# Will this change to a Trainium2 kernel pass its check?

The kernel runs 3 model parts in a row (electra, cnx2, lstm) on the 8 cores of one Trainium2 chip. It is written with Tile and Bass and kept as a source tree under src/, which a build step joins into one file. The check builds it, runs it in the instruction-level simulator with the race detector on, and compares the outputs with a reference. The source before the change passes.

## The change

~~~diff
--- a/src/cnx2/ffn.py
+++ b/src/cnx2/ffn.py
@@ -1,15 +1,12 @@
 from concourse import mybir
 from concourse.alu_op_type import AluOpType as Op
 from src.cnx2.config import COL, HK, KT, MT, OWN, PAD, POS, WIN
-from src.common.pe import zero
 from src.common.views import windows
 Act = mybir.ActivationFunctionType
 UP = ((3, 0), (3, 1), (0, 0))
 def up(env, s, b):
     nc, a, pe, act, dve = env.nc, env.arena, s.pe, s.act, s.dve
-    s.need(nc.tensor, f"c_wup{b}", "ones", "zeros")
-    for k in range(KT if b == 0 else 0):
-        zero(env, s.take((k // 2, k % 2)))
+    s.need(nc.tensor, f"c_wup{b}")
     ps = [s.take(bank)[:, PAD:PAD + POS] for bank in UP]
     hall = [a[f"c_hall{h}"][:].rearrange("p r (k t) -> p r k t", k=HK) for h in range(2)]
     def part(m, h):
--- a/src/cnx2/layer.py
+++ b/src/cnx2/layer.py
@@ -1,6 +1,7 @@
 from src.cnx2 import conv, ffn, finish, prepare, response
 from src.common.exchange import Mail
-from src.common.pe import spin
+from src.common.pe import linger, spin
+BANKS = tuple((k // 2, k % 2) for k in range(6))
 def run(env, s, loads, work):
     h_mail, y_mail = ([Mail(env, f"c_{n}{h}", renew=h == 1) for h in range(2)] for n in "hy")
     z_mail = Mail(env, "c_z", renew=True)
@@ -19,9 +20,13 @@
         if b == 0:
             prepare.diagonals(env, s, 1, 0, 3)
         pause(3 * b, h_mail[1])
-        spin(env, s, (1, 0), 3)
+        first, then = (BANKS[0:3], BANKS[3:6]) if b == 0 else (BANKS[2:3], ())
+        for bank in first:
+            spin(env, s, bank, 1)
         s.need(env.nc.tensor, f"c_wup{b}")
-        spin(env, s, (1, 0), 2)
+        for bank in then:
+            spin(env, s, bank, 1)
+        linger(env, s, (1, 0), (h_mail[0].sent, h_mail[0].sent.n), 1)
         ffn.up(env, s, b)
         response.share(env, s, b, z_mail)
         pause(3 * b + 1, z_mail)
@@ -35,7 +40,8 @@
         pause(3 * b + 2, y_mail[1])
         if b == 0:
             prepare.diagonals(env, s, 1, 5, 7)
-        spin(env, s, (3, 1), 3)
+        spin(env, s, (3, 1), 3 if b == 0 else 1)
+        linger(env, s, (3, 1), (y_mail[0].sent, y_mail[0].sent.n), 1)
         finish.add(env, s, b == 1)
     for h in range(2):
         s.need(env.nc.gpsimd, f"c_y1{h}")
--- a/src/common/pe.py
+++ b/src/common/pe.py
@@ -1,11 +1,11 @@
-def zero(env, bank):
-    a = env.arena
-    return env.nc.tensor.matmul(bank, lhsT=a["ones"][:], rhs=a["zeros"][:], start=True, stop=True)
 def spin(env, s, bank, n):
     a, ps = env.arena, s.take(bank)
     for _ in range(n):
         for j in range(4):
             env.nc.tensor.matmul(ps[32 * j:32 * j + 32, :], lhsT=a["ones"][:, 0:32], rhs=a["zeros"][:], start=True, stop=True)
+def linger(env, s, bank, sent, n):
+    sent[0].hold(env.nc.tensor, sent[1])
+    spin(env, s, bank, n)
 def transpose(env, out, src, ident):
     return env.nc.tensor.matmul(out, lhsT=src, rhs=ident, start=True, stop=True)
 
--- a/src/electra/rows.py
+++ b/src/electra/rows.py
@@ -3,7 +3,7 @@
 from src.cnx2 import prepare
 from src.common import columns, norm
 from src.common.constants import edge_masks
-from src.common.pe import spin
+from src.common.pe import linger, spin
 from src.electra.config import D, EPS, HEADS, KEEP
 Act = mybir.ActivationFunctionType
 HALF = D // 2
@@ -53,6 +53,7 @@
         cols = slice(HALF * half, HALF * half + HALF)
         nc.tensor.matmul(bank[half], lhsT=a["ident"][0:KEEP, 0:KEEP], rhs=a["e_res"][:, cols], start=True, stop=False)
         nc.tensor.matmul(bank[half], lhsT=a["ones"][0:1, 0:KEEP], rhs=a["e_rows"][0:1, 0, cols], start=False, stop=False)
+    linger(env, s, (3, 1), s.board["e_mix_sent"][0], 3)
     s.need(nc.tensor, "e_mixR")
     for half in range(2):
         for h in range(HEADS):
--- /dev/null
+++ b/src/lstm/last.py
@@ -0,0 +1,110 @@
+from concourse import mybir
+from concourse.alu_op_type import AluOpType as Op
+from src.common.exchange import Mail
+from src.common.pe import linger, transpose
+from src.lstm.config import SLOTS, UNITS
+from src.lstm.post import HALF, Post
+Act = mybir.ActivationFunctionType
+BLOCK = 64
+class Last(Post):
+    banks = {"project": (0, 0), "flip": (0, 1), "up": (0, 0), "turn": ((1, 1), (0, 1), (1, 1)), "down": ((3, 0), (2, 0), (2, 1)), "total": ((3, 1), (0, 0))}
+    root = "act"
+    def __init__(self, *args):
+        super().__init__(*args)
+        self.second = Mail(self.env, "l_x2")
+    def share_x(self):
+        a, env, r, i = self.a, self.env, self.r, self.ring
+        x, xT = self.X(), a["l_xT"][:, i, :, :].rearrange("p h r -> p (h r)")
+        half = lambda mail, h: mail.send(env, x[:, 6 * h:6 * h + 6, :], xT[:, r * h:r * h + r], "repeat", "R (k q) f -> S (q R) k f", k=6, q=16)
+        self.need(self.nc.gpsimd, "xT", "st")
+        half(self.x_mail, 0)
+        m = self.x_mail.send(env, a["l_stall"][0:r, i, :, :], a["l_st"][0:r, i, :], "repeat", "R p f -> S p R f")
+        self.note("x", (self.x_mail.arrived, m))
+        self.note("x_sent", (self.x_mail.sent, self.x_mail.sent.n))
+        self.note("xb", (self.second.arrived, half(self.second, 1)))
+    def up(self, first, end):
+        a, nc, s, bank, x = self.a, self.nc, self.s, self.banks["up"], self.X()
+        if first == 0:
+            self.scale()
+            linger(self.env, s, (1, 0), s.board[f"x_sent{self.g}"][0], 2)
+        else:
+            self.need(nc.tensor, "xb")
+        self.need(nc.tensor, "x")
+        ps = (s.take(bank) if first == 0 else a.banks[bank[0]][:, bank[1], :])[0:self.r, 0:384]
+        for k in range(first, end):
+            mm = nc.tensor.matmul(ps, lhsT=x[:, k, :], rhs=a["l_wmup"][:, k, :], start=k == 0, stop=k == SLOTS - 1)
+        if end == SLOTS:
+            self.note("up", (s.pe, s.pe(mm)))
+            s.done(s.pe, s.pe.n, "l_X", "l_wmup")
+    def finish(self):
+        a, nc, s, r, i = self.a, self.nc, self.s, self.r, self.ring
+        ps, mv = a.banks[self.banks["up"][0]][0:r, self.banks["up"][1], :], a["l_mv"][0:r, i, :]
+        cols = [slice(128 * m, 128 * m + 128) for m in range(3)]
+        self.need(nc.vector, "up", "scale")
+        self.before("turned", nc.vector, 2)
+        self.before("hid_read", nc.scalar, 2)
+        for e in (nc.scalar, nc.vector):
+            self.before("p_sent", e, 2)
+        s.need(nc.vector, "l_sums")
+        z = []
+        for c in cols:
+            zf = s.dve(nc.vector.scalar_tensor_tensor(out=a["l_zf"][0:r, c], in0=a["l_sums"][0:r, c], scalar=mv[:, 0:1], in1=ps[:, c], op0=Op.mult, op1=Op.add))
+            s.dve.hold(nc.vector, zf)
+            z.append(s.dve(nc.vector.tensor_scalar_mul(a["l_z"][0:r, i, c], a["l_zf"][0:r, c], mv[:, 2:3])))
+        s.give(self.banks["up"], s.dve, zf)
+        hid = [self.hidden(m, cols[m], z[m]) for m in range(2)]
+        self.env.stream.hold(nc.tensor, "l_wmdown")
+        banks = [s.take(bank)[0:r, :] for bank in self.banks["down"]]
+        for m in range(3):
+            if m == 1:
+                hid.append(self.hidden(2, cols[2], z[2]))
+            s.act.hold(nc.tensor, hid[m])
+            w = a["l_wmdown"][:, m, :].rearrange("p (s n f) -> p n s f", s=8, n=3)
+            for n in range(3):
+                mm = nc.tensor.matmul(banks[n].rearrange("p (s f) -> p s f", s=8), lhsT=a["l_hid"][:, i, m, 0:r], rhs=w[:, n], start=m == 0, stop=m == 2)
+                if m == 2:
+                    self.leave(n, banks[n], s.pe(mm))
+        s.done(s.pe, s.pe.n, "l_hid", "l_wmdown", "l_z", "ident")
+        s.done(s.act, s.act.n, "l_hid", "l_bmup", "l_psend")
+        s.done(s.dve, s.dve.n, "l_z", "l_zf", "l_mv", "l_sums", "l_psend")
+    def hidden(self, m, cols, z):
+        a, nc, s, r, bank = self.a, self.nc, self.s, self.r, self.banks["turn"][m]
+        ps = s.take(bank)[:, 0:r]
+        s.dve.hold(nc.tensor, z)
+        s.pe.hold(nc.scalar, s.pe(transpose(self.env, ps, a["l_z"][0:r, self.ring, cols], a["ident"][0:r, 0:r])))
+        s.need(nc.scalar, "l_bmup")
+        h = s.act(nc.scalar.activation(a["l_hid"][:, self.ring, m, 0:r], ps, Act.Relu, bias=a["l_bmup"][:, m:m + 1]))
+        s.give(bank, s.act, h)
+        return h
+    def leave(self, n, ps, mark):
+        a, nc, s, r = self.a, self.nc, self.s, self.r
+        out = a["l_psend"][0:r, self.ring, 512 * n:512 * n + 512]
+        if n == 1:
+            s.pe.hold(nc.scalar, mark)
+            line, m = s.act, s.act(nc.scalar.activation(out, ps, Act.Copy))
+        else:
+            s.pe.hold(nc.vector, mark)
+            line, m = s.dve, s.dve(nc.vector.tensor_copy(out=out, in_=ps))
+        s.give(self.banks["down"][n], line, m)
+        line.hold(nc.gpsimd, m)
+        dst = a["l_precv"][0:r, self.g, :, BLOCK * n:BLOCK * n + BLOCK]
+        self.note("precv", (self.p_mail.arrived, self.p_mail.send(self.env, dst, out, "rearrange", "R p (S f) -> S p R f")))
+    def total(self):
+        a, nc, s, g, r = self.a, self.nc, self.s, self.g, self.r
+        linger(self.env, s, (1, 0), (self.p_mail.sent, self.p_mail.sent.n), 1)
+        self.need(nc.tensor, "precv")
+        self.before("o_sent", nc.vector, 2)
+        for h, bank in enumerate(self.banks["total"]):
+            c = slice(HALF * h, HALF * h + HALF)
+            ps = s.take(bank)[0:r, 0:HALF]
+            self.bias(ps, "l_bmd", c)
+            for k in range(8):
+                mm = nc.tensor.matmul(ps, lhsT=a["ident"][0:r, 0:r], rhs=a["l_precv"][0:r, g, k, c], start=False, stop=k == 7)
+            s.pe.hold(nc.vector, s.pe(mm))
+            m = s.dve(nc.vector.tensor_tensor(out=a["l_own"][0:r, self.ring, c], in0=ps, in1=a["l_xo"][0:r, g, c], op=Op.add))
+            s.dve.hold(nc.gpsimd, m)
+            arrived = self.o_mail.send(self.env, a[f"l_out{g}"][0:r, :, c], a["l_own"][0:r, self.ring, c], "repeat", "R p f -> S p R f")
+        s.done(self.o_mail.arrived, arrived, f"l_out{g}")
+        s.done(s.pe, s.pe.n, "l_precv", "ident", "l_bmd", "ones")
+        s.done(s.dve, s.dve.n, "l_own", "l_xo")
+
--- a/src/lstm/layer.py
+++ b/src/lstm/layer.py
@@ -1,21 +1,22 @@
 from concourse import mybir
 from src.common import tables
 from src.common.exchange import Mail
-from src.common.pe import spin
+from src.common.pe import linger, spin
 from src.electra import leave
 from src.lstm import prepare, rows
 from src.lstm.config import STEPS, TILES
+from src.lstm.last import Last
 from src.lstm.post import Post
 from src.lstm.recur import Recurrence
 Act = mybir.ActivationFunctionType
 FILL = {
-    0: "rows 0, spin 4", 1: "rows 1, columns, spin 3", 2: "rows 2, bias, gain 0 6", 3: "sums 0 6, gain 6 12", 4: "0.project, spin 2, 0.flip",
-    5: "0.up 0 6, sums 6 9", 6: "sums 9 12, 0.up 6 12", 7: "0.turn, spin 1, 0.down 0 1", 8: "1.project, spin 2, 1.flip",
-    9: "0.down 2, 1.up 0 5", 10: "1.up 5 12", 11: "1.turn, 2.project 0, 1.down 0",
+    0: "rows 0, spin 6", 1: "rows 1, columns, spin 6", 2: "rows 2, bias, gain 0 6, spin 2", 3: "sums 0 6, gain 6 12, spin 2", 4: "0.project, spin 2, 0.flip",
+    5: "sums 6 12, spin 2", 6: "0.up 0 12", 7: "0.turn, spin 1, 0.down 0 1", 8: "0.down 2, 1.project", 9: "1.flip, spin 5", 10: "0.total, spin 3",
+    11: "1.up 0 6, 2.project 0",
 }
-LEE = {1: "y0", 2: "y0", 3: "y0", 4: "y0", 5: "0.share_x", 9: "1.share_x", 10: "0.share_parts"}
-TAIL = """2.project 1, 0.total, 0.share_out, 2.flip, 2.share_x, sqrt, 1.down 1 2, 1.share_parts, 2.up 0 12, 2.turn, 2.down 0 1 2,
-    2.share_parts, 1.total, 1.share_out, 2.total, 2.share_out"""
+LEE = {1: "y0", 2: "y0", 3: "y0", 4: "y0", 5: "0.share_x", 9: "0.share_parts", 10: "1.share_x", 11: "0.share_out"}
+TAIL = """2.project 1, 1.up 6 9, 2.flip, 2.share_x, sqrt, 1.up 9 12, spin 3, 1.turn, 1.down 0, 2.up 0 6, 1.down 1, 2.up 6 12, 1.down 2, 1.share_parts,
+    2.finish, 1.total, 1.share_out, 2.total"""
 RESIDUAL = {1: 0, 2: 1, 7: 2}
 STORES = {6: "e_y0all", 7: "l_y1r"}
 class Stages:
@@ -44,7 +45,7 @@
 def run(env, s, behind_y1, loads):
     env.stream.issue(s, behind_y1, gate=s.board["y1_sent"][0])
     mails = {n: Mail(env, f"l_{n}") for n in ("x0", "x1", "p0", "p1", "p2", "o0", "o1", "o2")}
-    posts = [Post(env, s, g, steps, mails[f"x{g % 2}"], mails[f"p{g}"], mails[f"o{g}"], g == len(TILES) - 1) for g, steps in enumerate(TILES)]
+    posts = [(Last if g == 2 else Post)(env, s, g, steps, mails[f"x{g % 2}"], mails[f"p{g}"], mails[f"o{g}"]) for g, steps in enumerate(TILES)]
     rec, y0 = Recurrence(env, s), leave.Share(env)
     stages = Stages(env, s, posts, y0)
     tables.warm(env, s, Act.Sigmoid)
@@ -83,6 +84,8 @@
         rec.gates_x(i + 1)
     rec.share(i)
     stages(FILL[i])
+    if i + 1 < STEPS:
+        linger(env, s, (1, 0), (rec.mails[i % 2].sent, rec.mails[i % 2].sent.n), 1)
     if i in RESIDUAL:
         posts[RESIDUAL[i]].residual()
 
--- a/src/lstm/post.py
+++ b/src/lstm/post.py
@@ -6,11 +6,11 @@
 Act = mybir.ActivationFunctionType
 HALF = UNITS // 2
 RINGS = {"project": (3, 1), "flip": (2, 0), "up": (3, 0), "turn": (2, 1), "down": ((3, 0), (2, 0), (2, 1)), "total": (3, 1)}
-LAST = {"project": (0, 0), "flip": (0, 1), "up": (1, 0), "turn": (1, 1), "down": ((0, 0), (0, 1), (1, 0)), "total": (1, 1)}
 class Post:
-    def __init__(self, env, s, g, steps, x_mail, p_mail, o_mail, last):
-        self.env, self.s, self.g, self.a, self.nc, self.steps, self.last = env, s, g, env.arena, env.nc, steps, last
-        self.r, self.ring, self.banks = BATCH * len(steps), g % 2, LAST if last else RINGS
+    banks, root = RINGS, "pool"
+    def __init__(self, env, s, g, steps, x_mail, p_mail, o_mail):
+        self.env, self.s, self.g, self.a, self.nc, self.steps = env, s, g, env.arena, env.nc, steps
+        self.r, self.ring = BATCH * len(steps), g % 2
         self.x_mail, self.p_mail, self.o_mail = x_mail, p_mail, o_mail
     def note(self, key, *marks):
         self.s.note(f"{key}{self.g}", *marks)
@@ -31,10 +31,10 @@
         if rows.start:
             self.s.pool.hold(self.nc.gpsimd, self.s.pool.n)
         self.s.done(self.s.pool, self.s.pool.n, "l_xres")
-    def bias(self, ps, name):
+    def bias(self, ps, name, cols=slice(0, UNITS)):
         a = self.a
         self.env.stream.hold(self.nc.tensor, name)
-        self.nc.tensor.matmul(ps, lhsT=a["ones"][0:1, 0:ps.shape[0]], rhs=a[name][:], start=True, stop=False)
+        self.nc.tensor.matmul(ps, lhsT=a["ones"][0:1, 0:ps.shape[0]], rhs=a[name][:, cols], start=True, stop=False)
     def keep(self, step):
         a, s, k = self.a, self.s, BATCH * self.steps.index(step)
         if k == 0:
@@ -106,9 +106,8 @@
     def scale(self):
         a, nc, s, r, i = self.a, self.nc, self.s, self.r, self.ring
         self.need(nc.vector, "x")
-        root = "act" if self.last else "pool"
-        m = norm.row_scale(self.env, s, a["l_stall"][0:r, i, :, :].rearrange("p r f -> p (r f)"), 8, a["l_mv"][0:r, i, :], EPS, root=root)
-        self.note("scale", (s.dve if root == "act" else s.pool, m))
+        m = norm.row_scale(self.env, s, a["l_stall"][0:r, i, :, :].rearrange("p r f -> p (r f)"), 8, a["l_mv"][0:r, i, :], EPS, root=self.root)
+        self.note("scale", (s.dve if self.root == "act" else s.pool, m))
         s.done(s.dve, s.dve.n, "l_stall", "l_mv")
         s.done(s.pool, s.pool.n, "l_mv", "half")
         s.done(s.act, s.act.n, "l_mv")
~~~

## Review

The diff removes the function zero and its calls in src/cnx2/ffn.py, and adds linger, which holds the tensor engine on a mail's sent count before spin. Open questions: who else names zero, which code sets e_mix_sent, and where are sent, hold and board defined and read?

~~~text
$ grep -rnE '\bzero\(|import.*zero|_sent|\.sent\b|spin\(|def hold|def need|def before|def take|def give|\.board|share_out' src
src/electra/layer.py:10:    issue(s, loads.third(env) + behind_mix(), gate=s.board["e_mix_sent"][0])
src/electra/rows.py:39:    spin(env, s, (3, 1), 2)
src/electra/rows.py:61:    spin(env, s, (3, 1), 2)
src/electra/leave.py:14:        spin(env, s, (3, 1), 0 if k < 3 else 3)
src/electra/ffn.py:20:        spin(env, s, (3, 1), 0 if k < 3 else 3)
src/electra/ffn.py:63:    spin(env, s, (3, 1), 2)
src/electra/attend.py:93:    s.note("e_mix_sent", (mail.sent, mail.sent.n))
src/cnx2/layer.py:8:        env.stream.issue(s, loads[i], gate=(mail.sent, mail.sent.n))
src/cnx2/layer.py:22:        spin(env, s, (1, 0), 3)
src/cnx2/layer.py:24:        spin(env, s, (1, 0), 2)
src/cnx2/layer.py:28:        spin(env, s, (3, 0), 2)
src/cnx2/layer.py:30:        spin(env, s, (3, 0), 2)
src/cnx2/layer.py:38:        spin(env, s, (3, 1), 3)
src/cnx2/layer.py:44:        s.note("y1_sent", (h_mail[h].sent, h_mail[h].sent.n))
src/cnx2/response.py:27:    spin(env, s, (3, 0), 1)
src/cnx2/conv.py:30:    spin(env, s, (1, 0), 1)
src/cnx2/conv.py:37:    spin(env, s, (1, 0), 1)
src/cnx2/ffn.py:4:from src.common.pe import zero
src/cnx2/ffn.py:12:        zero(env, s.take((k // 2, k % 2)))
src/cnx2/ffn.py:49:        mail[0].sent.hold(e, mail[0].sent.n)
src/cnx2/ffn.py:50:        mail[1].sent.hold(e, mail[1].sent.n)
src/common/lines.py:9:    def hold(self, engine, mark):
src/common/lines.py:13:        self.env, self.done_at, self.board, self.credit, self.settled = env, done, {}, {}, set()
src/common/lines.py:37:        self.board[name] = marks
src/common/lines.py:38:    def need(self, engine, *names):
src/common/lines.py:40:            for line, mark in self.board[name]:
src/common/lines.py:46:    def give(self, bank, line, mark):
src/common/lines.py:48:    def take(self, bank):
src/common/stream.py:36:    def hold(self, engine, *names, first=None):
src/common/exchange.py:10:        self.sent = Line(env.tc, f"{self.name}_out{len(self.outs) or ''}", env.nc.gpsimd.remote_dma_broadcast_local_sem_inc)
src/common/exchange.py:11:        self.outs.append(self.sent)
src/common/exchange.py:12:        env.transfers.append(self.sent)
src/common/exchange.py:14:        if self.renew and self.sent.n:
src/common/exchange.py:16:        env.nc.gpsimd.remote_dma_broadcast_einops(dst, src, self.arrived.sem, self.sent.sem, sizes=sizes or None, **{kind: pattern})
src/common/exchange.py:18:        self.sent.n += self.sent.step
src/common/pe.py:1:def zero(env, bank):
src/common/pe.py:4:def spin(env, s, bank, n):
src/lstm/recur.py:46:        mail.sent.hold(nc.vector, mail.sent.n)
src/lstm/layer.py:17:TAIL = """2.project 1, 0.total, 0.share_out, 2.flip, 2.share_x, sqrt, 1.down 1 2, 1.share_parts, 2.up 0 12, 2.turn, 2.down 0 1 2,
src/lstm/layer.py:18:    2.share_parts, 1.total, 1.share_out, 2.total, 2.share_out"""
(56 lines in all)
~~~

zero is named at src/cnx2/ffn.py 4 and 12 and src/common/pe.py 1 in the printed lines; send looks at renew and the sent count at exchange.py 14. The listing stopped at 40 of 56 lines, so share_out is not yet seen whole. How does a mail count sent and arrived, and when does renew replace the semaphore?

~~~text
$ cat -n src/common/exchange.py | sed -n '1,40p'
1	from src.common.lines import Line
2	ARRIVED = 16
3	class Mail:
4	    def __init__(self, env, name, renew=False):
5	        self.name, self.renew, self.outs = name, renew, []
6	        self.arrived = Line(env.tc, f"{name}_in", ARRIVED, fresh=True)
7	        env.transfers.append(self.arrived)
8	        self.own(env)
9	    def own(self, env):
10	        self.sent = Line(env.tc, f"{self.name}_out{len(self.outs) or ''}", env.nc.gpsimd.remote_dma_broadcast_local_sem_inc)
11	        self.outs.append(self.sent)
12	        env.transfers.append(self.sent)
13	    def send(self, env, dst, src, kind, pattern, **sizes):
14	        if self.renew and self.sent.n:
15	            self.own(env)
16	        env.nc.gpsimd.remote_dma_broadcast_einops(dst, src, self.arrived.sem, self.sent.sem, sizes=sizes or None, **{kind: pattern})
17	        self.arrived.n += ARRIVED
18	        self.sent.n += self.sent.step
19	        return self.arrived.n
20	    def close(self, s, dst, src):
21	        s.done(self.arrived, self.arrived.n, *dst)
22	        for sent in self.outs:
23	            s.done(sent, sent.n, *src)
24	def hello(env, s):
25	    a, mail = env.arena, Mail(env, "hello")
26	    s.need(env.nc.gpsimd, "half")
27	    mail.send(env, a["hello"][:].rearrange("p (r f) -> p r f", f=1), a["half"][0:1, 0:1], "repeat", "R p f -> S p R f")
28	    mail.close(s, ["hello"], ["half"])
~~~

The grep showed Line.hold at src/common/lines.py 9, need at 38, give at 46 and take at 48. What exactly do hold, need, take and done wait for, does take wait for the matmul writes of an earlier spin, and does need settle a name only once for all engines?

~~~text
$ cat -n src/common/lines.py | sed -n '1,70p'
1	from contextlib import contextmanager
2	class Line:
3	    def __init__(self, tc, name, step=1, fresh=False):
4	        self.sem, self.step, self.n, self.name = tc.alloc_semaphore(name, fresh=fresh), step, 0, name
5	    def __call__(self, inst):
6	        inst.then_inc(self.sem, self.step)
7	        self.n += self.step
8	        return self.n
9	    def hold(self, engine, mark):
10	        engine.wait_ge(self.sem, mark)
11	class Section:
12	    def __init__(self, env, done):
13	        self.env, self.done_at, self.board, self.credit, self.settled = env, done, {}, {}, set()
14	        self.pe, self.act, self.dve, self.pool = env.lines
15	    def done(self, line, mark, *names):
16	        whole = [self.env.arena[n][:] if isinstance(n, str) else self.env.arena.pair_of(n) for n in names]
17	        self.done_at.setdefault((line.sem, mark), []).extend(whole)
18	    def settle(self, engine, *keep):
19	        last, kept = {}, {line.sem.num for line in (*self.env.lines, *keep)}
20	        for line in self.env.transfers:
21	            if line.n and line.sem.num not in kept:
22	                last[line.sem.num] = (line.sem, line.n)
23	                self.settled.add(line.sem.num)
24	        for sem, mark in self.env.stream.ends():
25	            last[sem.num] = (sem, mark)
26	        for sem, mark in last.values():
27	            engine.wait_ge(sem, mark)
28	        dropped = [self.done_at.pop(key) for key in list(self.done_at) if key[0].num in last]
29	        listed = {t.tensor.name for tensors in self.done_at.values() for t in tensors}
30	        bare = {t.tensor.name: t for tensors in dropped for t in tensors if t.tensor.name not in listed}
31	        self.done_at.setdefault((self.pe.sem, self.pe.n), []).extend(bare.values())
32	    def close_lines(self):
33	        for line in (*self.env.lines, *self.env.transfers):
34	            if line.n and line.sem.num not in self.settled:
35	                self.done_at.setdefault((line.sem, line.n), [])
36	    def note(self, name, *marks):
37	        self.board[name] = marks
38	    def need(self, engine, *names):
39	        for name in names:
40	            for line, mark in self.board[name]:
41	                line.hold(engine, mark)
42	    def meet(self, *engines):
43	        for engine in engines:
44	            for line in self.env.lines:
45	                line.hold(engine, line.n)
46	    def give(self, bank, line, mark):
47	        self.credit[bank] = (line, mark)
48	    def take(self, bank):
49	        if bank in self.credit:
50	            line, mark = self.credit.pop(bank)
51	            line.hold(self.env.nc.tensor, mark)
52	        return self.env.arena.banks[bank[0]][:, bank[1], :]
53	@contextmanager
54	def section(env, name):
55	    done = {}
56	    with env.tc.tile_critical(name=name, done=done):
57	        sec = Section(env, done)
58	        yield sec
59	        sec.close_lines()
~~~

hold is a bare wait_ge on the engine, and take waits only for a credit that give left. A mail without renew keeps one sent line over its sends, so a count below its end could be met by a later send. Which sends of h_mail and y_mail stand before the new linger calls in src/cnx2/layer.py?

~~~text
$ cat -n src/cnx2/layer.py | sed -n '1,52p'
1	from src.cnx2 import conv, ffn, finish, prepare, response
2	from src.common.exchange import Mail
3	from src.common.pe import spin
4	def run(env, s, loads, work):
5	    h_mail, y_mail = ([Mail(env, f"c_{n}{h}", renew=h == 1) for h in range(2)] for n in "hy")
6	    z_mail = Mail(env, "c_z", renew=True)
7	    def pause(i, mail):
8	        env.stream.issue(s, loads[i], gate=(mail.sent, mail.sent.n))
9	        if i in work:
10	            work[i](((1, 0), (1, 1), (0, 1)))
11	    s.meet(env.nc.scalar, env.nc.vector)
12	    for b in range(2):
13	        conv.norm(env, s, conv.conv(env, s, b, lambda k: k % 4 if b == 0 else k))
14	        conv.share(env, s, h_mail)
15	        if b == 0:
16	            finish.enter(env, s)
17	        finish.residual(env, s, b)
18	        prepare.fold_up(env, s, b)
19	        if b == 0:
20	            prepare.diagonals(env, s, 1, 0, 3)
21	        pause(3 * b, h_mail[1])
22	        spin(env, s, (1, 0), 3)
23	        s.need(env.nc.tensor, f"c_wup{b}")
24	        spin(env, s, (1, 0), 2)
25	        ffn.up(env, s, b)
26	        response.share(env, s, b, z_mail)
27	        pause(3 * b + 1, z_mail)
28	        spin(env, s, (3, 0), 2)
29	        s.need(env.nc.tensor, "c_gs")
30	        spin(env, s, (3, 0), 2)
31	        if b == 0:
32	            prepare.diagonals(env, s, 1, 3, 5)
33	        response.scale(env, s)
34	        ffn.down(env, s, b, y_mail)
35	        pause(3 * b + 2, y_mail[1])
36	        if b == 0:
37	            prepare.diagonals(env, s, 1, 5, 7)
38	        spin(env, s, (3, 1), 3)
39	        finish.add(env, s, b == 1)
40	    for h in range(2):
41	        s.need(env.nc.gpsimd, f"c_y1{h}")
42	        m = h_mail[h].send(env, env.arena["y1all"][:, h, :, :], env.arena["c_y1"][:, h, :], "repeat", "R p f -> S p R f")
43	        s.note(f"y1all{h}", (h_mail[h].arrived, m))
44	        s.note("y1_sent", (h_mail[h].sent, h_mail[h].sent.n))
45	        h_mail[h].close(s, [f"c_hall{h}", "y1all"], [f"c_h{h}", "c_y1"])
46	        y_mail[h].close(s, ["c_recv"], ["c_send"])
47	    z_mail.close(s, ["c_sizes"], ["c_ssq"])
~~~

The grep showed src/electra/attend.py 93 noting e_mix_sent, which the new linger in src/electra/rows.py awaits on the tensor engine. Which sends stand behind that mark, and does it name a single pair of line and count as linger expects?

~~~text
$ cat -n src/electra/attend.py | sed -n '50,95p'
50	        s.give(bank, act, copied[n])
51	    def combine(n):
52	        pt, bank = a["e_pT"][:, n % 2, :, :], (3, n % 2)
53	        mx = s.take(bank)[0:64, 0:128]
54	        act.hold(nc.tensor, copied[n])
55	        for k in range(TILES):
56	            mm = nc.tensor.matmul(mx, lhsT=a["e_v"][:, k, :], rhs=pt[:, k, :], start=k == 0, stop=k == TILES - 1)
57	        mixed[n] = pe(mm)
58	    def keep(n):
59	        t, bank = ORDER[n], (3, n % 2)
60	        mx = a.banks[3][0:64, n % 2, 0:128]
61	        pe.hold(nc.vector, mixed[n])
62	        at = HALO + 128 * (t - 2) if t >= 2 else A_AT + 128 * t
63	        kept[n] = dve(nc.vector.tensor_scalar(out=mix[:, at:at + 128], in0=mx, scalar1=a["e_bv32"][:], scalar2=None, op0=Op.add))
64	        s.give(bank, dve, kept[n])
65	    s.need(nc.tensor, "e_qk", "e_v", "e_pad")
66	    scores(0)
67	    scores(1)
68	    peak(0)
69	    soften(0)
70	    peak(1)
71	    for n in range(TILES + 2):
72	        if n + 1 < TILES:
73	            soften(n + 1)
74	        if n + 2 < TILES:
75	            scores(n + 2)
76	        if n < TILES:
77	            normalize(n)
78	            turn(n)
79	        if n + 2 < TILES:
80	            peak(n + 2)
81	        if n >= 2:
82	            keep(n - 2)
83	        if 0 < n <= TILES:
84	            combine(n - 1)
85	        if n == 4:
86	            dve.hold(nc.gpsimd, kept[2])
87	            pool.hold(nc.gpsimd, zeros)
88	            mail.send(env, a["e_mixR"][0:64, :, 0:WIN], windows(mix[:], 0, B_ROWS, 8, WIN), "rearrange", "R e S t -> S e R t")
89	    dve.hold(nc.gpsimd, kept[TILES - 1])
90	    b = mail.send(env, a["e_mixR"][0:64, :, WIN:KEEP], windows(mix[:], A_AT, A_ROWS, 8, A_ROWS), "rearrange", "R e S t -> S e R t")
91	    tables.warm(env, s, Act.Sqrt)
92	    s.note("e_mixR", (mail.arrived, b))
93	    s.note("e_mix_sent", (mail.sent, mail.sent.n))
94	    mail.close(s, ["e_mixR"], ["e_mixT"])
95	    s.done(pe, pe.n, "e_qT", "e_kT", "e_v", "e_p", "e_pT")
~~~

The new class Last in src/lstm/last.py derives from Post in src/lstm/post.py and defines share_x, up, finish and total, among others. How do the inherited methods take, give, note and free tiles?

~~~text
$ cat -n src/lstm/post.py | sed -n '8,87p'
8	RINGS = {"project": (3, 1), "flip": (2, 0), "up": (3, 0), "turn": (2, 1), "down": ((3, 0), (2, 0), (2, 1)), "total": (3, 1)}
9	LAST = {"project": (0, 0), "flip": (0, 1), "up": (1, 0), "turn": (1, 1), "down": ((0, 0), (0, 1), (1, 0)), "total": (1, 1)}
10	class Post:
11	    def __init__(self, env, s, g, steps, x_mail, p_mail, o_mail, last):
12	        self.env, self.s, self.g, self.a, self.nc, self.steps, self.last = env, s, g, env.arena, env.nc, steps, last
13	        self.r, self.ring, self.banks = BATCH * len(steps), g % 2, LAST if last else RINGS
14	        self.x_mail, self.p_mail, self.o_mail = x_mail, p_mail, o_mail
15	    def note(self, key, *marks):
16	        self.s.note(f"{key}{self.g}", *marks)
17	    def need(self, engine, *keys):
18	        self.s.need(engine, *(f"{key}{self.g}" for key in keys))
19	    def before(self, key, engine, n=1):
20	        if self.g >= n:
21	            self.s.need(engine, f"{key}{self.g - n}")
22	    def residual(self):
23	        a, g, r, row = self.a, self.g, self.r, BATCH * self.steps[0]
24	        rows = slice(row % 128, row % 128 + r)
25	        src = a["l_y1r"][rows, row // 128, bass.ds(self.env.pid["pool"] % 4 * UNITS, UNITS)]
26	        self.s.need(self.nc.gpsimd, f"l_y1r{row // 128}")
27	        self.before("xo_made", self.nc.gpsimd, 2)
28	        if rows.start:
29	            self.s.pool.hold(self.nc.gpsimd, self.s.pool.n)
30	        self.note("xres", (self.s.pool, self.s.pool(self.nc.gpsimd.tensor_copy(out=a["l_xres"][0:r, self.ring, :], in_=src))))
31	        if rows.start:
32	            self.s.pool.hold(self.nc.gpsimd, self.s.pool.n)
33	        self.s.done(self.s.pool, self.s.pool.n, "l_xres")
34	    def bias(self, ps, name):
35	        a = self.a
36	        self.env.stream.hold(self.nc.tensor, name)
37	        self.nc.tensor.matmul(ps, lhsT=a["ones"][0:1, 0:ps.shape[0]], rhs=a[name][:], start=True, stop=False)
38	    def keep(self, step):
39	        a, s, k = self.a, self.s, BATCH * self.steps.index(step)
40	        if k == 0:
41	            self.before("kept_read", self.nc.vector)
42	        m = s.dve(self.nc.vector.tensor_copy(out=a["l_tr"][:, :, k:k + BATCH], in_=a["l_hT"][:, step + 1, :].rearrange("p (c b) -> p c b", b=BATCH)))
43	        self.note("kept", (s.dve, m))
44	        s.done(s.dve, m, "l_tr", "l_hT")
45	    def project(self, part=None):
46	        a, nc, s, g, r = self.a, self.nc, self.s, self.g, self.r
47	        bank, xo = self.banks["project"], a["l_xo"][0:r, g, :]
48	        ps = (a.banks[bank[0]][:, bank[1], :] if part else s.take(bank))[:, 0:UNITS]
49	        if part:
50	            out, h = ps[r - BATCH:r, :], lambda c: a["l_hT"][:, self.steps[-1] + 1, BATCH * c:BATCH * c + BATCH]
51	        else:
52	            n = r if part is None else r - BATCH
53	            out, h = ps[0:n, :], lambda c: a["l_tr"][:, c, 0:n]
54	            self.need(nc.tensor, "kept")
55	        self.env.stream.hold(nc.tensor, "l_wo")
56	        self.bias(out, "l_bo")
57	        for c in range(SLOTS):
58	            mm = nc.tensor.matmul(out, lhsT=h(c), rhs=a["l_wo"][:, weight_slot(c), :], start=False, stop=c == SLOTS - 1)
59	        m = s.pe(mm)
60	        self.note("kept_read", (s.pe, m))
61	        if part == 0:
62	            return
63	        s.pe.hold(nc.vector, m)
64	        self.need(nc.vector, "xres")
65	        self.before("flipped", nc.vector, 2)
66	        self.before("x_sent", nc.vector, 2)
67	        x = [s.dve(nc.vector.tensor_tensor(out=out, in0=ps[0:r, :], in1=a["l_xres"][0:r, self.ring, :], op=Op.add)) for out in (a["l_xs"][0:r, self.ring, :], xo)]
68	        s.give(bank, s.dve, x[1])
69	        self.note("xs", (s.dve, x[0]))
70	        self.note("xo_made", (s.dve, x[1]))
71	        s.dve.hold(nc.vector, x[1])
72	        st = s.dve(nc.vector.bn_stats(out=a["l_st"][0:r, self.ring, :], in_=xo))
73	        self.note("st", (s.dve, st))
74	        s.done(s.pe, m, "l_hT", "l_tr", "l_wo", "l_bo", "ones")
75	        s.done(s.dve, st, "l_xres", "l_xo", "l_st", "l_xs")
76	    def flip(self):
77	        a, nc, s, r = self.a, self.nc, self.s, self.r
78	        ps, xs = s.take(self.banks["flip"]), a["l_xs"][0:r, self.ring, :]
79	        self.need(nc.tensor, "xs")
80	        for h in range(2):
81	            mm = transpose(self.env, ps[0:HALF, r * h:r * h + r], xs[:, HALF * h:HALF * h + HALF], a["ident"][0:r, 0:r])
82	        m = s.pe(mm)
83	        self.note("flipped", (s.pe, m))
84	        s.pe.hold(nc.scalar, m)
85	        self.before("x_sent", nc.scalar, 2)
86	        out = a["l_xT"][:, self.ring, :, :].rearrange("p h r -> p (h r)")[:, 0:2 * r]
87	        c = s.act(nc.scalar.activation(out, ps[0:HALF, 0:2 * r], Act.Copy))
~~~

The diff changes the stage order in src/lstm/layer.py and gives the last tile its own share_x, up, finish and total. How do the methods from scale on order x, up and down?

~~~text
$ cat -n src/lstm/post.py | sed -n '88,167p'
88	        s.give(self.banks["flip"], s.act, c)
89	        self.note("xT", (s.act, c))
90	        s.done(s.pe, m, "l_xs", "ident")
91	        s.done(s.act, c, "l_xT")
92	    def X(self):
93	        return self.a["l_X"][:, self.ring, :, :].rearrange("p s r -> p (s r)")[:, 0:SLOTS * self.r].rearrange("p (s r) -> p s r", s=SLOTS)
94	    def share_x(self):
95	        a, env, nc, mail, r, i = self.a, self.env, self.nc, self.x_mail, self.r, self.ring
96	        self.need(nc.gpsimd, "st")
97	        self.need(nc.gpsimd, "xT")
98	        mail.send(env, a["l_stall"][0:r, i, :, :], a["l_st"][0:r, i, :], "repeat", "R p f -> S p R f")
99	        x, xT = self.X(), a["l_xT"][:, i, :, :].rearrange("p h r -> p (h r)")
100	        for h in range(2):
101	            m = mail.send(env, x[:, 6 * h:6 * h + 6, :], xT[:, r * h:r * h + r], "repeat", "R (k q) f -> S (q R) k f", k=6, q=16)
102	        self.note("x", (mail.arrived, m))
103	        self.note("x_sent", (mail.sent, mail.sent.n))
104	        if self.g:
105	            mail.close(self.s, ["l_X", "l_stall"], ["l_xT", "l_st"])
106	    def scale(self):
107	        a, nc, s, r, i = self.a, self.nc, self.s, self.r, self.ring
108	        self.need(nc.vector, "x")
109	        root = "act" if self.last else "pool"
110	        m = norm.row_scale(self.env, s, a["l_stall"][0:r, i, :, :].rearrange("p r f -> p (r f)"), 8, a["l_mv"][0:r, i, :], EPS, root=root)
111	        self.note("scale", (s.dve if root == "act" else s.pool, m))
112	        s.done(s.dve, s.dve.n, "l_stall", "l_mv")
113	        s.done(s.pool, s.pool.n, "l_mv", "half")
114	        s.done(s.act, s.act.n, "l_mv")
115	    def up(self, first, end):
116	        a, nc, s, r, i, bank, ks = self.a, self.nc, self.s, self.r, self.ring, self.banks["up"], range(first, end)
117	        if first == 0:
118	            self.scale()
119	        ps = (s.take(bank) if ks[0] == 0 else a.banks[bank[0]][:, bank[1], :])[0:r, 0:MID]
120	        self.need(nc.tensor, "x")
121	        s.need(nc.tensor, "l_wmup")
122	        x = self.X()
123	        for k in ks:
124	            mm = nc.tensor.matmul(ps, lhsT=x[:, k, :], rhs=a["l_wmup"][:, k, :], start=k == 0, stop=k == SLOTS - 1)
125	        if ks[-1] != SLOTS - 1:
126	            return
127	        m = s.pe(mm)
128	        s.pe.hold(nc.vector, m)
129	        self.need(nc.vector, "scale")
130	        s.need(nc.vector, "l_sums")
131	        self.before("turned", nc.vector, 2)
132	        z, mv = a["l_zf"][0:r, :], a["l_mv"][0:r, i, :]
133	        m2 = s.dve(nc.vector.scalar_tensor_tensor(out=z, in0=a["l_sums"][0:r, :], scalar=mv[:, 0:1], in1=ps, op0=Op.mult, op1=Op.add))
134	        s.give(self.banks["up"], s.dve, m2)
135	        s.dve.hold(nc.vector, m2)
136	        z = s.dve(nc.vector.tensor_scalar_mul(a["l_z"][0:r, i, :], z, mv[:, 2:3]))
137	        self.note("z", (s.dve, z))
138	        s.done(s.pe, m, "l_X", "l_wmup")
139	        s.done(s.dve, z, "l_z", "l_zf", "l_mv", "l_sums")
140	    def turn(self):
141	        a, nc, s, r, i = self.a, self.nc, self.s, self.r, self.ring
142	        ps = s.take(self.banks["turn"])[:, 0:3 * r].rearrange("p (m r) -> p m r", m=3)
143	        self.need(nc.tensor, "z")
144	        for m in range(3):
145	            mm = transpose(self.env, ps[:, m, :], a["l_z"][0:r, i, 128 * m:128 * m + 128], a["ident"][0:r, 0:r])
146	        mark = s.pe(mm)
147	        self.note("turned", (s.pe, mark))
148	        s.pe.hold(nc.scalar, mark)
149	        s.need(nc.scalar, "l_bmup")
150	        self.before("hid_read", nc.scalar, 2)
151	        for m in range(3):
152	            h = s.act(nc.scalar.activation(a["l_hid"][:, i, m, 0:r], ps[:, m, :], Act.Relu, bias=a["l_bmup"][:, m:m + 1]))
153	            self.note(f"hid{m}_", (s.act, h))
154	        s.give(self.banks["turn"], s.act, h)
155	        s.done(s.pe, mark, "l_z", "ident")
156	        s.done(s.act, h, "l_hid", "l_bmup")
157	    def down(self, *ns):
158	        a, nc, s, r, i = self.a, self.nc, self.s, self.r, self.ring
159	        self.env.stream.hold(nc.tensor, "l_wmdown")
160	        for e in (nc.scalar, nc.vector):
161	            self.before("p_sent", e, 2)
162	        for n in ns:
163	            bank = self.banks["down"][n]
164	            ps = s.take(bank)[0:r, :]
165	            for m in range(3):
166	                self.need(nc.tensor, f"hid{m}_")
167	                mm = nc.tensor.matmul(ps, lhsT=a["l_hid"][:, i, m, 0:r], rhs=a["l_wmdown"][:, m, 512 * n:512 * n + 512], start=m == 0, stop=m == 2)
~~~

The diff changes FILL, LEE and TAIL in src/lstm/layer.py, and adds a linger on the recurrence mail's sent count after the FILL stages of each step but the last. How are the stages run, in what order do fill and lee entries come, and what closes the mails at the end?

~~~text
$ cat -n src/lstm/layer.py | sed -n '8,87p'
8	from src.lstm.post import Post
9	from src.lstm.recur import Recurrence
10	Act = mybir.ActivationFunctionType
11	FILL = {
12	    0: "rows 0, spin 4", 1: "rows 1, columns, spin 3", 2: "rows 2, bias, gain 0 6", 3: "sums 0 6, gain 6 12", 4: "0.project, spin 2, 0.flip",
13	    5: "0.up 0 6, sums 6 9", 6: "sums 9 12, 0.up 6 12", 7: "0.turn, spin 1, 0.down 0 1", 8: "1.project, spin 2, 1.flip",
14	    9: "0.down 2, 1.up 0 5", 10: "1.up 5 12", 11: "1.turn, 2.project 0, 1.down 0",
15	}
16	LEE = {1: "y0", 2: "y0", 3: "y0", 4: "y0", 5: "0.share_x", 9: "1.share_x", 10: "0.share_parts"}
17	TAIL = """2.project 1, 0.total, 0.share_out, 2.flip, 2.share_x, sqrt, 1.down 1 2, 1.share_parts, 2.up 0 12, 2.turn, 2.down 0 1 2,
18	    2.share_parts, 1.total, 1.share_out, 2.total, 2.share_out"""
19	RESIDUAL = {1: 0, 2: 1, 7: 2}
20	STORES = {6: "e_y0all", 7: "l_y1r"}
21	class Stages:
22	    def __init__(self, env, s, posts, y0):
23	        self.env, self.s, self.posts, self.share = env, s, posts, y0
24	    def __call__(self, names):
25	        for name, *args in (n.split() for n in names.split(",") if n.strip()):
26	            tile, _, what = name.rpartition(".")
27	            getattr(self.posts[int(tile)] if tile else self, what)(*map(int, args))
28	    def spin(self, n):
29	        spin(self.env, self.s, (1, 0), n)
30	    def rows(self, t):
31	        rows.turn(self.env, self.s, t)
32	    def columns(self):
33	        prepare.mlp_columns(self.env, self.s)
34	    def bias(self):
35	        prepare.mlp_bias(self.env, self.s)
36	    def gain(self, a, b):
37	        prepare.mlp_gain(self.env, self.s, range(a, b))
38	    def sums(self, a, b):
39	        prepare.mlp_sums(self.env, self.s, range(a, b), (2, 1))
40	    def sqrt(self):
41	        tables.warm(self.env, self.s, Act.Sqrt)
42	    def y0(self):
43	        self.share.quarter(self.s)
44	def run(env, s, behind_y1, loads):
45	    env.stream.issue(s, behind_y1, gate=s.board["y1_sent"][0])
46	    mails = {n: Mail(env, f"l_{n}") for n in ("x0", "x1", "p0", "p1", "p2", "o0", "o1", "o2")}
47	    posts = [Post(env, s, g, steps, mails[f"x{g % 2}"], mails[f"p{g}"], mails[f"o{g}"], g == len(TILES) - 1) for g, steps in enumerate(TILES)]
48	    rec, y0 = Recurrence(env, s), leave.Share(env)
49	    stages = Stages(env, s, posts, y0)
50	    tables.warm(env, s, Act.Sigmoid)
51	    rows.gather(env, s)
52	    for i in range(STEPS):
53	        step(env, s, rec, posts, i, stages)
54	        env.stream.issue(s, loads[i] if i < len(loads) else [], gate=(s.dve, rec.copied))
55	        if i in STORES:
56	            s.done(s.dve, rec.copied, STORES[i])
57	    rec.close()
58	    rec.mails[(STEPS - 1) % 2].arrived.hold(env.nc.tensor, rec.arrived[STEPS])
59	    stages(TAIL)
60	    s.settle(env.nc.scalar, *(p.o_mail.arrived for p in posts), y0.mail.arrived)
61	    return posts
62	def step(env, s, rec, posts, i, stages):
63	    nc = env.nc
64	    if i == 0:
65	        env.stream.hold(nc.tensor, "l_bin", "l_wback")
66	        s.need(nc.tensor, "l_start", "l_win")
67	        rec.bias(0)
68	        rec.gates_h(0, stop=False)
69	        s.need(nc.tensor, "y1t_first0")
70	        rec.gates_x(0, range(0, 3))
71	        s.need(nc.tensor, "y1t_first1")
72	        rec.ready = s.pe(rec.gates_x(0, range(3, 6), stop=True))
73	        s.need(nc.tensor, "y1t")
74	    else:
75	        rec.gates_h(i)
76	        for e in (nc.vector, nc.gpsimd):
77	            rec.mails[(i - 1) % 2].arrived.hold(e, rec.arrived[i])
78	        next(p for p in posts if i - 1 in p.steps).keep(i - 1)
79	        stages(LEE.get(i, ""))
80	    rec.cell(i)
81	    if i + 1 < STEPS:
82	        rec.bias(i + 1)
83	        rec.gates_x(i + 1)
84	    rec.share(i)
85	    stages(FILL[i])
86	    if i in RESIDUAL:
87	        posts[RESIDUAL[i]].residual()
~~~

settle waits on the used transfer lines except the kept ones; layer.py 60 keeps the o_mail arrivals and the y0 arrivals. Still open, hazard A: the new linger in src/electra/rows.py spins in bank (3, 1) amid accumulation started just before it. Which banks does that accumulation lie in?

~~~text
$ cat -n src/electra/rows.py | sed -n '26,72p'
26	def normalize(env, s, parts, residual):
27	    nc, a, t, nx, dve = env.nc, env.arena, env.arena["e_t"], env.arena["e_nx"], s.dve
28	    for h in range(2):
29	        cols, src = slice(HALF * h, HALF * h + HALF), parts[h][0]
30	        s.pe.hold(nc.vector, parts[h][1])
31	        if residual:
32	            s.need(nc.vector, residual)
33	            m = dve(nc.vector.tensor_tensor(out=t[:, cols], in0=src, in1=a["e_x1"][:, cols], op=Op.add))
34	            s.give((0, h), dve, m)
35	            dve.hold(nc.vector, m)
36	            src = t[:, cols]
37	        m = norm.row_chunk_stats(env, s, a["e_stats"], h, src)
38	    dve.hold(nc.tensor, m)
39	    spin(env, s, (3, 1), 2)
40	    m = norm.row_scale(env, s, a["e_stats"], 2, a["e_mv"][:], EPS)
41	    dve.hold(nc.vector, m)
42	    src = lambda k: t[:, 128 * k:128 * k + 128] if residual else parts[k // 2][0][:, 128 * (k % 2):128 * (k % 2) + 128]
43	    marks = [norm.row_normal(env, s, nx[:, 128 * k:128 * k + 128], src(k), a["e_mv"]) for k in range(4)]
44	    for h in range(0 if residual else 2):
45	        s.give((0, h), dve, marks[2 * h + 1])
46	    return marks
47	def mix_out(env, s):
48	    nc, a, vec, x1, pe, pool = env.nc, env.arena, env.arena["e_vec"], env.arena["e_x1"], s.pe, s.pool
49	    parts = []
50	    env.stream.hold(nc.tensor, "e_wo", "e_res")
51	    bank = [s.take((0, half))[0:KEEP, 0:HALF] for half in range(2)]
52	    for half in range(2):
53	        cols = slice(HALF * half, HALF * half + HALF)
54	        nc.tensor.matmul(bank[half], lhsT=a["ident"][0:KEEP, 0:KEEP], rhs=a["e_res"][:, cols], start=True, stop=False)
55	        nc.tensor.matmul(bank[half], lhsT=a["ones"][0:1, 0:KEEP], rhs=a["e_rows"][0:1, 0, cols], start=False, stop=False)
56	    s.need(nc.tensor, "e_mixR")
57	    for half in range(2):
58	        for h in range(HEADS):
59	            mm = nc.tensor.matmul(bank[half], lhsT=a["e_mixR"][:, h, :], rhs=a["e_wo"][:, h, HALF * half:HALF * half + HALF], start=False, stop=h == HEADS - 1)
60	        parts.append((bank[half], pe(mm)))
61	    spin(env, s, (3, 1), 2)
62	    s.done(pe, pe.n, "e_mixR", "e_wo", "e_res", "e_rows", "ident")
63	    marks = normalize(env, s, parts, None)
64	    s.dve.hold(nc.gpsimd, marks[-1])
65	    s.need(nc.gpsimd, "e_vec")
66	    m = pool(nc.gpsimd.tensor_tensor(out=x1[:], in0=a["e_nx"][:], in1=vec[:, 0, :], op=Op.mult))
67	    pool.hold(nc.gpsimd, m)
68	    s.note("e_x1", (pool, pool(nc.gpsimd.tensor_tensor(out=x1[:], in0=x1[:], in1=a["e_bias"][:], op=Op.add))))
69	    return marks
~~~

Hazard A is closed: the open accumulation of mix_out is in (0, 0) and (0, 1) (src/electra/rows.py 51-55), the linger in (3, 1). Hazard B: the zeroing removed from cnx2/ffn.py may have covered more than the six spun banks, or ordered ones and zeros. What do up and down read from those banks?

~~~text
$ cat -n src/cnx2/ffn.py | sed -n '1,75p'
1	from concourse import mybir
2	from concourse.alu_op_type import AluOpType as Op
3	from src.cnx2.config import COL, HK, KT, MT, OWN, PAD, POS, WIN
4	from src.common.pe import zero
5	from src.common.views import windows
6	Act = mybir.ActivationFunctionType
7	UP = ((3, 0), (3, 1), (0, 0))
8	def up(env, s, b):
9	    nc, a, pe, act, dve = env.nc, env.arena, s.pe, s.act, s.dve
10	    s.need(nc.tensor, f"c_wup{b}", "ones", "zeros")
11	    for k in range(KT if b == 0 else 0):
12	        zero(env, s.take((k // 2, k % 2)))
13	    ps = [s.take(bank)[:, PAD:PAD + POS] for bank in UP]
14	    hall = [a[f"c_hall{h}"][:].rearrange("p r (k t) -> p r k t", k=HK) for h in range(2)]
15	    def part(m, h):
16	        for i in range(HK):
17	            k = HK * h + i
18	            mm = nc.tensor.matmul(ps[m].rearrange("p (r t) -> p r t", t=OWN), lhsT=a[f"c_wup{b}"][:, k, 128 * m:128 * m + 128],
19	                                  rhs=hall[h][:, :, i, :], start=k == 0, stop=k == KT - 1)
20	        return mm
21	    s.need(nc.tensor, "c_hall0")
22	    part(0, 0)
23	    part(1, 0)
24	    s.need(nc.tensor, "c_hall1")
25	    marks = [pe(part(0, 1)), pe(part(1, 1))]
26	    part(2, 0)
27	    marks.append(pe(part(2, 1)))
28	    for m in range(MT):
29	        pe.hold(nc.scalar, marks[m])
30	        g = act(nc.scalar.activation(a["c_hid"][:, m, :], ps[m], Act.Gelu_apprx_tanh, bias=a[f"c_bup{b}"][:, m:m + 1]))
31	        s.give(UP[m], act, g)
32	        act.hold(nc.vector, g)
33	        q = dve(nc.vector.scalar_tensor_tensor(out=a["c_junk"][:, m, :], in0=a["c_hid"][:, m, :], scalar=1.0, in1=a["c_hid"][:, m, :], op0=Op.mult, op1=Op.mult, accum_out=a["c_ssq"][:, m:m + 1]))
34	    s.note("c_ssq", (dve, q))
35	    s.note("c_hid", (act, g))
36	    s.done(pe, pe.n, "c_hall0", "c_hall1", f"c_wup{b}")
37	    s.done(act, g, f"c_bup{b}")
38	    s.done(dve, dve.n, "c_junk", "c_ssq")
39	def down(env, s, b, mail):
40	    nc, a, pe, act, dve = env.nc, env.arena, s.pe, s.act, s.dve
41	    ps = [s.take((k // 2, k % 2)) for k in range(KT)]
42	    w, evac, ls = a[f"c_wdown{b}"], [], a[f"c_col{b}"][:, COL["ls"]:COL["ls"] + KT]
43	    env.stream.hold(nc.tensor, f"c_wdown{b}")
44	    s.need(nc.tensor, "c_hid_0")
45	    for k in range(KT):
46	        nc.tensor.matmul(ps[k][:, PAD:PAD + POS], lhsT=w[:, 0, 128 * k:128 * k + 128], rhs=a["c_hid"][:, 0, :], start=True, stop=False)
47	    s.need(nc.tensor, "c_hid_1", "c_hid_2")
48	    for e in (nc.scalar, nc.vector):
49	        mail[0].sent.hold(e, mail[0].sent.n)
50	        mail[1].sent.hold(e, mail[1].sent.n)
51	    for k in range(KT):
52	        for m in (1, 2):
53	            mm = nc.tensor.matmul(ps[k][:, PAD:PAD + POS], lhsT=w[:, m, 128 * k:128 * k + 128], rhs=a["c_hid"][:, m, :], start=False, stop=m == 2)
54	        mark = pe(mm)
55	        src = windows(ps[k], 0, OWN, 8, WIN)
56	        dst = a["c_send"][:, k // HK, :, :].rearrange("p s (k t) -> p s k t", k=HK)[:, :, k % HK, :]
57	        if k % 2 == 0:
58	            pe.hold(nc.scalar, mark)
59	            evac.append((act, act(nc.scalar.activation(dst, src, Act.Copy, scale=ls[:, k:k + 1]))))
60	        else:
61	            pe.hold(nc.vector, mark)
62	            evac.append((dve, dve(nc.vector.tensor_scalar_mul(dst, src, ls[:, k:k + 1]))))
63	        s.give((k // 2, k % 2), *evac[k])
64	        if k % HK == HK - 1:
65	            h = k // HK
66	            for line, m in evac[-2:]:
67	                line.hold(nc.gpsimd, m)
68	            arrived = mail[h].send(env, a["c_recv"][:, h, :, :], a["c_send"][:, h, :, :].rearrange("p s f -> p (s f)"), "rearrange", "R p (S f) -> S p R f")
69	            s.note(f"c_recv{h}", (mail[h].arrived, arrived))
70	    s.done(pe, pe.n, f"c_wdown{b}", "c_hid")
71	    s.done(act, act.n, "c_send", f"c_col{b}")
72	    s.done(dve, dve.n, "c_send", f"c_col{b}")
~~~

Hazards B and C: the count of zeroed banks depends on KT, and the marks for ones and zeros were needed by the tensor engine in cnx2/ffn.py before. What are KT, PAD and POS?

~~~text
$ grep -rnE '^(KT|MT|POS|PAD|WIN|OWN|TILES|STEPS|KEEP)\b|"zeros"|"out\{|\(\(?k // 2|s\.(take|give)\(|banks\[|o_sent|hid_read|l_out|kernel_sem' src
src/electra/config.py:4:WIN = B_ROWS + 2 * HALO
src/electra/config.py:5:KEEP = WIN + A_ROWS
src/electra/config.py:6:TILES = ROWS // 128
src/electra/rows.py:17:        ps = s.take(bank)[0:KEEP, :]
src/electra/rows.py:21:        s.give(bank, s.act, s.act(nc.scalar.activation(out, ps, Act.Copy)))
src/electra/rows.py:34:            s.give((0, h), dve, m)
src/electra/rows.py:45:        s.give((0, h), dve, marks[2 * h + 1])
src/electra/rows.py:51:    bank = [s.take((0, half))[0:KEEP, 0:HALF] for half in range(2)]
src/electra/leave.py:11:        ps = s.take(bank)[:, 0:WIN]
src/electra/leave.py:17:            s.give(bank, act, act(nc.scalar.activation(xb[:, k, :], ps, Act.Identity, bias=col[:, 12 + k:13 + k], scale=col[:, 8 + k:9 + k])))
src/electra/leave.py:20:            s.give(bank, dve, dve(nc.vector.tensor_scalar(out=xb[:, k, :], in0=ps, scalar1=col[:, 8 + k:9 + k], scalar2=col[:, 12 + k:13 + k], op0=Op.mult, op1=Op.add)))
src/electra/ffn.py:17:        ps = s.take(bank)[:, 0:KEEP]
src/electra/ffn.py:27:        s.give(bank, *evac[k])
src/electra/ffn.py:35:        bank = s.take(BANKS[g])
src/electra/ffn.py:46:        s.give(BANKS[g], act, done[g])
src/electra/ffn.py:57:        ps = s.take((0, half))[0:KEEP, 0:HALF]
src/electra/attend.py:20:            ps = s.take((n % 2, i))
src/electra/attend.py:25:        peaked[n] = dve(nc.vector.tensor_reduce(out=a["e_max"][:, n:n + 1], in_=a.banks[n % 2][:, :, 0:320], axis=mybir.AxisListType.XY, op=Op.max, negate=True))
src/electra/attend.py:30:        expd[n] = act(nc.scalar.activation(a["e_p"][:, n % 2, :].rearrange("p (i c) -> p i c", i=2), a.banks[n % 2][:, :, 0:320], Act.Exp,
src/electra/attend.py:33:            s.give((n % 2, i), act, expd[n])
src/electra/attend.py:41:        ps = s.take(bank)
src/electra/attend.py:50:        s.give(bank, act, copied[n])
src/electra/attend.py:53:        mx = s.take(bank)[0:64, 0:128]
src/electra/attend.py:60:        mx = a.banks[3][0:64, n % 2, 0:128]
src/electra/attend.py:64:        s.give(bank, dve, kept[n])
src/electra/qkv.py:14:        ps = s.take(bank)
src/electra/qkv.py:25:        s.give(bank, *copied[t])
src/electra/qkv.py:29:        qk, v = a.banks[2][:, t // 4, 128 * (t % 4):128 * (t % 4) + 128], a.banks[3][:, 0, 64 * t:64 * t + 64]
src/electra/qkv.py:38:        m = dve(nc.vector.tensor_scalar(out=a["e_qT"][0:64, cols], in0=a.banks[2][0:64, i, 0:width], scalar1=a["e_bqk32"][0:64, :], scalar2=0.125, op0=Op.add, op1=Op.mult))
src/electra/qkv.py:40:        s.give((2, i), act, act(nc.scalar.activation(a["e_kT"][0:64, cols], a.banks[2][64:128, i, 0:width], Act.Identity, bias=a["e_bqk32"][64:128, :])))
src/electra/qkv.py:57:    m = dve(nc.vector.tensor_copy(out=a["e_v"][:], in_=a.banks[3][:, 0, 0:320].rearrange("p (t e) -> p t e", t=TILES)))
src/electra/qkv.py:58:    s.give((3, 0), dve, m)
src/cnx2/config.py:1:POS, CH, HID = 384, 768, 3072
src/cnx2/config.py:2:OWN, HALO = 48, 3
src/cnx2/config.py:3:WIN = OWN + 2 * HALO
src/cnx2/config.py:4:KT, MT = CH // 128, 3
src/cnx2/config.py:10:PAD = HALO
src/cnx2/response.py:21:    bank, den, sc, hid = s.take((3, 1)), a["c_den"], a["c_scale"], a["c_hid"]
src/cnx2/response.py:30:    s.give((3, 1), dve, m)
src/cnx2/conv.py:13:        ps = s.take((0, h))[:, PAD:PAD + HALF]
(108 lines in all)
~~~

Hazard D: Last sends the parts in leave and the output in total, without share_parts and share_out, and calls close on none of x_mail, second, p_mail and o_mail. The lines of src/lstm/post.py printed so far end inside down at 167. Which notes and closes did the rest of down, share_parts, total and share_out give that later code still needs?

~~~text
$ cat -n src/lstm/post.py | sed -n '168,225p'
168	            m = s.pe(mm)
169	            out = a["l_psend"][0:r, i, 512 * n:512 * n + 512]
170	            if n == 1:
171	                s.pe.hold(nc.scalar, m)
172	                mark = (s.act, s.act(nc.scalar.activation(out, ps, Act.Copy)))
173	            else:
174	                s.pe.hold(nc.vector, m)
175	                mark = (s.dve, s.dve(nc.vector.tensor_copy(out=out, in_=ps)))
176	            self.note(f"part{n}_", mark)
177	            s.give(bank, *mark)
178	        self.note("hid_read", (s.pe, m))
179	        s.done(s.pe, s.pe.n, "l_hid", "l_wmdown")
180	        s.done(s.act, s.act.n, "l_psend")
181	        s.done(s.dve, s.dve.n, "l_psend")
182	    def share_parts(self):
183	        r = self.r
184	        for n in range(3):
185	            self.need(self.nc.gpsimd, f"part{n}_")
186	        m = self.p_mail.send(self.env, self.a["l_precv"][0:r, self.g, :, :], self.a["l_psend"][0:r, self.ring, :], "rearrange", "R p (S f) -> S p R f")
187	        self.note("precv", (self.p_mail.arrived, m))
188	        self.s.done(self.p_mail.arrived, m, "l_precv")
189	        self.note("p_sent", (self.p_mail.sent, self.p_mail.sent.n))
190	        self.s.done(self.p_mail.sent, self.p_mail.sent.n, "l_psend")
191	    def total(self):
192	        a, nc, s, g, r = self.a, self.nc, self.s, self.g, self.r
193	        ps = s.take(self.banks["total"])[0:r, 0:UNITS]
194	        self.bias(ps, "l_bmd")
195	        self.need(nc.tensor, "precv")
196	        for k in range(8):
197	            mm = nc.tensor.matmul(ps, lhsT=a["ident"][0:r, 0:r], rhs=a["l_precv"][0:r, g, k, :], start=False, stop=k == 7)
198	        m = s.pe(mm)
199	        s.pe.hold(nc.vector, m)
200	        self.before("o_sent", nc.vector, 2)
201	        self.note("own", (s.dve, s.dve(nc.vector.tensor_tensor(out=a["l_own"][0:r, self.ring, :], in0=ps, in1=a["l_xo"][0:r, g, :], op=Op.add))))
202	        s.give(self.banks["total"], s.dve, s.dve.n)
203	        s.done(s.pe, m, "l_precv", "ident", "l_bmd", "ones")
204	        s.done(s.dve, s.dve.n, "l_own", "l_xo")
205	    def share_out(self):
206	        r = self.r
207	        self.need(self.nc.gpsimd, "own")
208	        m = self.o_mail.send(self.env, self.a[f"l_out{self.g}"][0:r, :, :], self.a["l_own"][0:r, self.ring, :], "repeat", "R p f -> S p R f")
209	        self.s.done(self.o_mail.arrived, m, f"l_out{self.g}")
210	        self.note("o_sent", (self.o_mail.sent, self.o_mail.sent.n))
211	        self.s.done(self.o_mail.sent, self.o_mail.sent.n, "l_own")
212	    def store(self):
213	        row = BATCH * self.steps[0]
214	        self.nc.sync.dma_start(out=self.env.outs[2][row:row + self.r, :], in_=self.a[f"l_out{self.g}"][0:self.r, :, :].rearrange("p r f -> p (r f)"))
~~~

Hazard B is closed for the count: KT = 768 // 128 = 6 (src/cnx2/config.py 1, 4), equal to the six BANKS. Hazard D: no printed line outside Last needs p_sent2, o_sent2 or own2. Conv, recurrence and many take lines stay unread, since the listing stopped at 40 of 108.

## Verdict

1. The change adds waits on sent counts, moves stages and splits the last tile's sends; linger waits come after their sends, so no cycle shows in the read lines.
2. Zeroing: cnx2/ffn.py 11-12 cleared KT = 6 banks. The new spins cover the same six, 4 blocks of 32 rows each, before ffn.up, so the pad columns read at ffn.py 55 stay written. The dropped need of ones and zeros is likely harmless, as the spin at layer.py 22 stood before it; its first wait was not read.
3. rows.py: the open sums lie in (0, 0) and (0, 1), the linger in (3, 1).
4. Last, input: x0 carries 3 + 2 = 5 sends and x2 waits for 5 * 16 = 80, its final count; the other half has its own line, awaited before slots 6 to 11.
5. Last, output: three part sends give 48 and two output sends give 32, both awaited whole. Each block of 64 columns lands in its own place of l_precv. l_out2 is released at 32, and settle (lines.py 18-31) waits for the used transfer lines other than the o_mail and y0 arrivals, which layer.py 60 keeps.
6. PSUM: project, up and total share (0, 0) through credits; turn reuses (1, 1) after hid 0; down takes (3, 0), (2, 0), (2, 1) after tile 1 gives them.
7. Open: the banks of recur.py and the semaphore limit, unread. The risk that weighs most is the bank sharing in step 6, and it likely holds.

Forecast: passes.

## The check

~~~text
tile_stack_electra_cnx2_lstm.py: 42 modules, 1858 lines
Relative error of output 0 in the simulator: 4.166e-03
Relative error of output 1 in the simulator: 5.172e-03
Relative error of output 2 in the simulator: 6.189e-03
1 passed
~~~

## What the pass rests on

The check passed, with output 2 at 6.189e-03, so the forecast held. One safety that rests on new code is the wait on xb in Last.up, as the second half of x now travels on its own mail. Without that wait, does the check report the read of l_X by slots 6 to 11?

In src/lstm/last.py share_x sends slots 6 to 11 of l_X on the mail l_x2, while the mark x counts the arrivals of the first half and the statistics. The wait on xb in up is what orders the matmuls of slots 6 to 11 behind the incoming writes of the second half from the 8 cores. Without it the tensor engine reads l_X with no order to those writes, and the race detector should report a data race on l_X.

~~~diff
--- a/src/lstm/last.py
+++ b/src/lstm/last.py
@@ -27,8 +27,6 @@
         if first == 0:
             self.scale()
             linger(self.env, s, (1, 0), s.board[f"x_sent{self.g}"][0], 2)
-        else:
-            self.need(nc.tensor, "xb")
         self.need(nc.tensor, "x")
         ps = (s.take(bank) if first == 0 else a.banks[bank[0]][:, bank[1], :])[0:self.r, 0:384]
         for k in range(first, end):
~~~

Data race: the build should succeed, and the run should likely stop with RaceCondition between a remote DMA write into l_X and a tensor engine matmul of 2.up 6 12 that reads it.

~~~text
tile_stack_electra_cnx2_lstm.py: 42 modules, 1856 lines
E   concourse.bass_interp.WorkerRaceCondition: Worker process crashed during simulation: 1 (exit code 1), 2 (exit code 1), 3 (exit code 1), 5 (exit code 1), 6 (exit code 1), 7 (exit code 1), 8 (exit code 1)
E   Worker 1 raised bass_rust.RaceCondition: Multi-core race on timed_kernel/l_X_138: prior op issued by core 0, current op issued by core 0 (detected on core 0)
E   READ(timed_kernel/l_X_138) without proper synchronization with prior op WRITE(timed_kernel/l_X_138) that updates l_x2_in to 2, but this READ only waited on l_x2_in >= 0.
E   Prior Instruction I-3801 :  PL RemoteDMABroadcastHostgenTriggerAnt out=[dt.bfloat16@timed_kernel/l_X_138_set+768:[[3072, 128], [1, 768]]] in=[dt.bfloat16@timed_kernel/l_xT_143_set+128:[[512, 96], [1, 128]]] contiguous_bytes=256 remote_sem=163 remote_sem_name=l_x2_in local_sem_update=SyncUpdate(sync_type='semaphore', id=164, ant_name='l_x2_out', update_mode='sem-add-imm', update_value=16, update_reg=None) src_stride_d=0 src_stride_i=4194304 src_stride_j=262144 dst_stride_s=262144 dst_stride_i=256 dst_stride_j=2097152 dim_i=6 dim_j=16 dst_shared=False cce=0 cce_dtype=0 replica_group_size=8 port_peer_only=False  layer=timed_kernel
E   Current Instruction I-3896 :  PE Matmult wait:S[l_x0_in]>=80 out=[dt.float32@pair0_set:[[1024, 128], [1, 384]]] in=[dt.bfloat16@timed_kernel/l_wmup_132_set+2304:[[4608, 128], [1, 384]], dt.bfloat16@timed_kernel/l_X_138_set+768:[[3072, 128], [1, 128]]] start_tensor_calc=False stop_tensor_calc=False tile_size=(128, 128) tile_position=(0, 0)  layer=timed_kernel
E   Prior WRITE AP: PhysicalAccessPattern(ap=[[24576, 16], [128, 6], [1, 128]], offset=768, dtype=dt.bfloat16, dynamic_ap_info=None, memref='timed_kernel/l_X_138', memsetref='timed_kernel/l_X_138_set', shape_register=None, bass_ap=None)
E   Current READ AP: PhysicalAccessPattern(ap=[[3072, 128], [1, 128]], offset=768, dtype=dt.bfloat16, dynamic_ap_info=None, memref='timed_kernel/l_X_138', memsetref='timed_kernel/l_X_138_set', shape_register=None, bass_ap=None)
E   Shadow view of prior WRITE:1649
E   Shadow view of current READ:1732
E   Prior Instruction Traceback:
E     File "test_sim_stack_electra_cnx2_lstm.py", line 1161, in test_tile_stack_electra_cnx2_lstm
E       _rtest()
E     File "test_sim_stack_electra_cnx2_lstm.py", line 867, in test_tile_stack_electra_cnx2_lstm
E       _ret = tile_stack_electra_cnx2_lstm_kernel(tc, ins, outs)
E     File "src/main.py:13, in tile_stack_electra_cnx2_lstm_kernel
E       schedule__run(common_env__Env(tc, ins, outs))
E     File "src/schedule.py:38, in schedule__run
E       posts = lstm_layer__run(env, s, up[0:4], [up[4:6], up[6:8], *([m] for m in md)])
E     File "src/lstm/layer.py:60, in lstm_layer__run
E       stages(lstm_layer__TAIL)
E     File "src/lstm/layer.py:28, in __call__
E       getattr(self.posts[int(tile)] if tile else self, what)(*map(int, args))
E     File "src/lstm/last.py:24, in share_x
E       self.note("xb", (self.second.arrived, half(self.second, 1)))
E     File "src/lstm/last.py:18, in <lambda>
E       half = lambda mail, h: mail.send(env, x[:, 6 * h:6 * h + 6, :], xT[:, r * h:r * h + r], "repeat", "R (k q) f -> S (q R) k f", k=6, q=16)
E     File "src/common/exchange.py:16, in send
E       env.nc.gpsimd.remote_dma_broadcast_einops(dst, src, self.arrived.sem, self.sent.sem, sizes=sizes or None, **{kind: pattern})
E     File "concourse/bass.py", line 830, in remote_dma_broadcast_einops
E   Current Instruction Traceback:
E     File "test_sim_stack_electra_cnx2_lstm.py", line 1161, in test_tile_stack_electra_cnx2_lstm
E       _rtest()
E     File "test_sim_stack_electra_cnx2_lstm.py", line 867, in test_tile_stack_electra_cnx2_lstm
E       _ret = tile_stack_electra_cnx2_lstm_kernel(tc, ins, outs)
E     File "src/main.py:13, in tile_stack_electra_cnx2_lstm_kernel
E       schedule__run(common_env__Env(tc, ins, outs))
E     File "src/schedule.py:38, in schedule__run
E       posts = lstm_layer__run(env, s, up[0:4], [up[4:6], up[6:8], *([m] for m in md)])
E     File "src/lstm/layer.py:60, in lstm_layer__run
...
E     File "src/lstm/last.py:33, in up
E       mm = nc.tensor.matmul(ps, lhsT=x[:, k, :], rhs=a["l_wmup"][:, k, :], start=k == 0, stop=k == lstm_config__SLOTS - 1)
E   caused by RuntimeError: in instruction I-3896: OpDebugInfo(OpDebugInfoData { op_name: None, tensorizer_id: None, filename: Some("tile_stack_electra_cnx2_lstm.py"), lineno: Some(1486), bass_funcname: Some("lstm_last__Last.up"), kernel_name: Some("test_tile_stack_electra_cnx2_lstm:timed_kernel"), 
E   (The other workers' errors are in this exception's `raised`, and on stderr.)
1 failed
~~~

## Why

In src/lstm/last.py, share_x sends slots 0 to 5 of l_X and the statistics on l_x0, and slots 6 to 11 on l_x2. The mark x covers l_x0_in alone, and the wait on xb in up stands ahead of the matmuls of slots 6 to 11. With that wait removed, the run ended in RaceCondition: the matmul reading l_X at offset 768 waited for l_x0_in >= 80, but for no arrival on l_x2_in. This isolates that one wait; the zeroing by spins, the bank sharing and the waits on sent counts were not tested separately. In the source before the change and in the version that passed, the matmuls over l_X stood behind waits on the arrivals that filled their slots; the version lacking the wait on xb raced.

Read before the verdict: src/common/exchange.py:1-40, src/common/lines.py:1-70, src/cnx2/layer.py:1-52, src/electra/attend.py:50-95, src/lstm/post.py:8-87, src/lstm/post.py:88-167, src/lstm/layer.py:8-87, src/electra/rows.py:26-72, src/cnx2/ffn.py:1-75, src/lstm/post.py:168-225.
